# Will this change to a Trainium2 kernel pass its check?

The kernel runs 3 model parts in a row (qwen306, citri, f5) on the 8 cores of one Trainium2 chip. It is written with Tile and Bass and kept as a source tree under src/, which a build step joins into one file. The check builds it, runs it in the instruction-level simulator with the race detector on, and compares the outputs with a reference. The source before the change passes.

## The change

~~~diff
--- a/src/citri/conv.py
+++ b/src/citri/conv.py
@@ -17,11 +17,12 @@
     work = stat[:OWN, 8:20].rearrange("p (n s) -> p n s", s=6)
     row_stats(k, stat[:OWN, 0:2], halves, work)
     inv_sqrt(k, stat[:OWN, 2:3], stat[:OWN, 1:2], EPS)
+    filler(1)
     mean, scale, move = stat[:OWN, 0:1], stat[:OWN, 2:3], stat[:OWN, 3:4]
     low, high = halves
     nc.vector.scalar_tensor_tensor(move, mean, -1.0, scale, ALU.mult, ALU.mult)
     nc.vector.tensor_scalar(z[:, :384], low, mean, scale, ALU.subtract, ALU.mult)
     nc.scalar.activation(z[:, 384:], high, ACT.Identity, bias=move, scale=scale)
     features(k, B_HT, z, ht, lambda t: k.vec.col(name("g_a", b), t), lambda t: k.vec.col(name("b_a", b), t), "ht")
-    filler(1)
+    filler(2)
 
--- a/src/citri/entry.py
+++ b/src/citri/entry.py
@@ -42,13 +42,11 @@
     gone = sent(k)
     x.receive(0)
     f_mod.add_one(k)
-    q_ffn.rest(k, last_ones, range(3, 9))
-    f_rows.prepare(k)
-    q_ffn.rest(k, last_ones, range(9, 24))
+    f_rows.columns(k)
+    q_ffn.rest(k, last_ones, range(3, 20))
     x.close()
     before, after = neighbours(k, flat, 0)
     nc.vector.tensor_copy(xt[:, :, :HALO], before)
     nc.vector.tensor_copy(xt[:, :, HALO + OWN : WIDE], after)
-    q_ffn.end(k, last_ones)
-    k.stream.fill(2, gone)
+    return last_ones, gone
 
--- a/src/common/stream.py
+++ b/src/common/stream.py
@@ -2,7 +2,7 @@
 from src.common.types import BF16, P, row_bytes
 SLOT = 8192
 RUN = 1024
-SLOTS, EXTRA = 12, (4, 1, 1)
+SLOTS, EXTRA = 12, (4, 2)
 def plan(p, first, grown, shrunk, last):
     p.add("ring", [P, SLOT // 2], BF16, first, last, copies=SLOTS)
     for i, stages in enumerate(zip(grown, shrunk)):
--- a/src/f5/config.py
+++ b/src/f5/config.py
@@ -10,7 +10,7 @@
 COLS = ("core_a", "core_b", "hbm")
 SHARDS = {f"f5_{w}": (None, COLS) for w in ("w_q", "w_k", "w_v", "w_mod")} | {f"f5_{b}": (COLS,) for b in ("b_q", "b_k", "b_v", "b_mod")}
 WIDE = 3 * HEADS * HEAD
-B_MOD, B_SUM, B_ROWS, B_WIDE, B_TRIG, B_FOLD = 7, (3, 4), 2, (3, 4), (3, 4), (0, 1)
+B_MOD, B_SUM, B_ROWS, B_WIDE, B_TRIG, B_FOLD = 7, (3, 4), 2, (3, 4), (3, 4), (1, 2)
 B_QKV, B_SPREAD, B_TURN, B_VT, B_Y1 = (0, 1, 2), 6, (3, 4), 5, 7
 B_S, B_TOP, B_ST, B_PV, B_MIX = ((0, 1, 5, 7), (0, 1, 6, 0)), 7, (3, 4, 5, 2), (0, 1), 6
 B_PROJ, B_PAIR, B_H2, B_UP, B_HT, B_DOWN = (0, 1), 3, (2, 5), (4, 6), (3, 5), (0, 1)
--- a/src/f5/plan.py
+++ b/src/f5/plan.py
@@ -57,10 +57,11 @@
 DOWNS = (0, 2, 1, 3)
 def mod_loads():
     return [Load(f"f.mod{i}", "f5_w_mod", (512 * i, 512 * i + 512), (0, 768)) for i in range(2)]
+def qkv_loads():
+    return [Load("f.wqkv", parts=[Part(f"f5_w_{w}", (0, WIDTH), (0, 128), 128 * i) for i, w in enumerate("qkv")])]
 def loads():
     rows = (0, WIDTH)
-    out = [Load("f.wqkv", parts=[Part(f"f5_w_{w}", rows, (0, 128), 128 * i) for i, w in enumerate("qkv")])]
-    out += [Load(f"f.wo{i}", "f5_w_o", (512 * i, 512 * i + 512), rows) for i in range(2)]
+    out = [Load(f"f.wo{i}", "f5_w_o", (512 * i, 512 * i + 512), rows) for i in range(2)]
     out += [Load(f"f.up{i}", "f5_w_up", (256 * i, 256 * i + 256), (0, HIDDEN)) for i in range(4)]
     out += [Load(f"f.down{i}", "f5_w_down", (512 * i, 512 * i + 512), rows) for i in DOWNS]
     return out
--- a/src/f5/rows.py
+++ b/src/f5/rows.py
@@ -3,14 +3,18 @@
 from src.f5.config import B_ROWS, B_WIDE, HALF, KT, OWN
 from src.f5.mod import vector
 NAMES = ("gate2", "bias2", "gate5", "bias5")
-def prepare(k):
+def columns(k):
     nc, cols = k.nc, k.sb("f.cols")
     for i, (m, bias) in enumerate(((2, "f5_b_o"), (5, "f5_b_down"))):
         nc.vector.tensor_copy(cols[:, 16 * i : 16 * i + 8], vector(k, m))
         nc.vector.tensor_tensor(cols[:, 16 * i + 8 : 16 * i + 16], vector(k, m), k.vec.col(bias, 0, KT), ALU.mult)
-    ps, rows = k.bank(B_ROWS, [32, P], F32, "rows"), k.sb("f.rows")
-    nc.tensor.transpose(ps[:], cols[:], k.consts.ident32[:])
-    nc.gpsimd.memset(rows[:], 0.0)
+    k.nc.gpsimd.memset(k.sb("f.rows")[:], 0.0)
+def turn(k):
+    ps = k.bank(B_ROWS, [32, P], F32, "rows")
+    k.nc.tensor.transpose(ps[:], k.sb("f.cols")[:], k.consts.ident32[:])
+    return ps
+def split(k, ps):
+    nc, rows = k.nc, k.sb("f.rows")
     nc.vector.tensor_copy(rows[:32, 0, :], ps[:])
     nc.vector.tensor_tensor(rows[:32, 1, :], ps[:], rows[:32, 0, :], ALU.subtract)
 def pick(k, v):
--- a/src/qwen306/ffn.py
+++ b/src/qwen306/ffn.py
@@ -55,7 +55,6 @@
         for name in (f"q.{w}{j}{half}" for w in ("gate", "up") for half in range(2)):
             k.stream.done(name)
         k.stream.eager = False
-    k.stream.fill(3)
 def feed(k, ps, n, a, b):
     w = k.stream.take(f"q.down{n // 4}")[:, n % 4, a:b]
     return k.nc.tensor.matmul(ps[:], lhsT=k.sb("q.hidt", n // 4)[:, n % 4, :], rhs=w, start=n == 0, stop=n == 4 * BLOCKS - 1)
--- a/src/qwen306/pipeline.py
+++ b/src/qwen306/pipeline.py
@@ -18,12 +18,12 @@
     qkv.leave(k, 0, ps)
     boot.turn_rows(k)
     qkv.scales(k, 0)
-    qkv.turn_x(k, 2, B_XT[2])
+    k.stream.fill(SLOTS, qkv.turn_x(k, 2, B_XT[2]))
     ps = qkv.project(k, 1, B_EARLY[2])
     boot.turn_columns(k)
     qkv.row_square(k, 1)
     qkv.leave(k, 1, ps)
-    k.stream.fill(SLOTS, qkv.turn_x(k, 3, B_XT[0]))
+    qkv.turn_x(k, 3, B_XT[0])
     ps = qkv.project(k, 2, B_EARLY[0])
     qkv.rope(k, 0)
     qkv.scales(k, 1)
@@ -83,10 +83,9 @@
             step(k, j)
             if j == 1:
                 k.stream.grow(0)
-                k.stream.fill(3)
+                k.stream.fill(4)
             if j == 3:
                 k.stream.grow(1)
-                k.stream.grow(2)
                 proj.send_early(k, x)
         attn.turn_mix(k, TILES - 1)
         proj.send_late(k, x)
--- a/src/schedule.py
+++ b/src/schedule.py
@@ -42,7 +42,7 @@
     first, last = STAGES[0], STAGES[-1]
     consts.plan(p, first, last)
     vectors.plan(p, sheets, first, last)
-    stream.plan(p, first, ("q_attn", "q_late", "q_late"), ("q_ffn", "q_ffn", "c_1"), last)
+    stream.plan(p, first, ("q_attn", "q_late"), ("q_ffn", "q_ffn"), last)
     warm.plan(p, first, last)
     q_plan.buffers(p)
     c_plan.buffers(p)
@@ -56,7 +56,7 @@
         k.arena = Arena(make_plan(sheets), sbuf, psum)
         k.vec = vectors.Vectors(k, sheets)
         q, c = q_plan.loads(), [(c_plan.ups(b), c_plan.downs(b)) for b in range(2)]
-        loads = q[:4] + f_plan.mod_loads() + q[4:] + sum(c[0], []) + sum(c[1], []) + f_plan.loads()
+        loads = q[:4] + f_plan.mod_loads() + q[4:] + sum(c[0], []) + f_plan.qkv_loads() + sum(c[1], []) + f_plan.loads()
         k.stream = stream.Stream(k, loads)
         boot(k)
         f5(k, citri(k, qwen(k)))
@@ -96,26 +96,32 @@
     return x
 def citri(k, x):
     with k.tc.manual_schedule(engines={ENG.PE, ENG.Activation, ENG.DVE, ENG.Pool}):
-        c_entry.enter(k, x)
+        last_ones, gone = c_entry.enter(k, x)
         banks, wide = c_conv.open_banks(k), []
         c_conv.convolve(k, 0, banks, k.sb("c.xt"))
         for b in range(2):
             x = c_squeeze.open_exchange(k, b, [] if b else [q_out.arrivals(k)])
             c_squeeze.half_scale(k, b)
-            def filler(late):
-                if late == b == 0:
-                    wide.extend(f_rows.pick(k, v) for v in range(2))
-                    f_rows.leave(k, 0, wide[0])
-                    warm.hold(k, c_config.B_HT[0], 3)
-                elif b == 0:
-                    f_rows.leave(k, 1, wide[1])
-                elif not late:
-                    wide.append(f_rows.pick(k, 3))
-                    f_rows.leave(k, 3, wide[3])
-                    warm.hold(k, c_config.B_HT[0], 4)
-                else:
-                    f_fold.clear(k)
-                    c_squeeze.residual(k, gate, y)
+            def filler(step):
+                if step == 0 and b == 0:
+                    wide.append(f_rows.turn(k))
+                    q_ffn.rest(k, last_ones, range(20, 24))
+                    warm.hold(k, c_config.B_HT[1], 6)
+                elif step == 0:
+                    f_rows.leave(k, 2, f_rows.pick(k, 2))
+                    warm.hold(k, c_config.B_HT[0], 5)
+                elif step == 1 and b == 0:
+                    f_rows.split(k, wide[0])
+                    f_rows.leave(k, 0, f_rows.pick(k, 0))
+                elif step == 2:
+                    f_rows.leave(k, 2 * b + 1, f_rows.pick(k, 2 * b + 1))
+                    if b == 0:
+                        q_ffn.end(k, last_ones)
+                        k.stream.fill(4, gone)
+                    else:
+                        f_fold.clear(k)
+                        c_squeeze.residual(k, gate, y)
+                        f_fold.weights(k)
             c_conv.norm(k, b, banks, filler)
             if b == 0:
                 q_out.send(k, x)
@@ -126,16 +132,11 @@
             if b == 0:
                 moves, banks = f_fold.moves(k) + biases.moves(k, "f.bup", [("f5_b_up", 0)]), c_conv.open_banks(k)
                 c_conv.convolve(k, 1, banks, k.sb("c.xt"), last=False)
-                k.stream.fill(3, gone)
+                k.stream.fill(5, gone)
                 stream.burst(k, "small2", moves)
-                k.stream.fill(1)
-                wide.append(f_rows.pick(k, 2))
-                f_rows.leave(k, 2, wide[2])
+                warm.hold(k, c_config.B_HOLD, 3)
             else:
-                k.stream.shrink(2)
-                f_fold.weights(k)
-                f_fold.corrections(k)
-                f_fold.tables(k)
+                warm.hold(k, c_config.B_HOLD, 10)
             x.close()
             c_squeeze.pool(k, b)
             gate = c_squeeze.gate(k, b)
@@ -148,10 +149,12 @@
             c_squeeze.final(k, gate, y, tiles)
             f_entry.send(k, x, part)
         f_entry.note(k, x)
-        warm.hold(k, f_config.B_VT, 10)
         k.stream.fill(6, sent(k))
         c_out.share(k, x)
         f_qkv.preset(k)
+        f_fold.corrections(k)
+        f_fold.tables(k)
+        warm.hold(k, f_config.B_VT, 4)
     return x
 def f5(k, x):
     with k.tc.manual_schedule(engines={ENG.PE, ENG.Activation, ENG.DVE, ENG.SP, ENG.Pool}):
~~~

## Review

Nothing has been printed yet beyond the diff, which reworks the weight ring's extra slots, the load order and the place of the row and fold work. This look asks how src/common/stream.py places slots, grows and shrinks them, and what fill, take and done wait for.

~~~text
$ cat -n src/common/stream.py | sed -n '1,80p'
1	from src.common.order import wait_for
2	from src.common.types import BF16, P, row_bytes
3	SLOT = 8192
4	RUN = 1024
5	SLOTS, EXTRA = 12, (4, 1, 1)
6	def plan(p, first, grown, shrunk, last):
7	    p.add("ring", [P, SLOT // 2], BF16, first, last, copies=SLOTS)
8	    for i, stages in enumerate(zip(grown, shrunk)):
9	        p.add(f"ring.{i}", [P, SLOT // 2], BF16, *stages, copies=EXTRA[i])
10	def place_of(slot):
11	    if slot < SLOTS:
12	        return "ring", slot
13	    slot -= SLOTS
14	    for step, n in enumerate(EXTRA):
15	        if slot < n:
16	            return f"ring.{step}", slot
17	        slot -= n
18	class Part:
19	    def __init__(self, source, rows, cols, at=0):
20	        self.source, self.rows, self.cols, self.at = source, rows, cols, at
21	def split(source, rows, cols):
22	    cuts = [*range(cols[0], cols[1], RUN), cols[1]]
23	    return [Part(source, rows, (a, b), a - cols[0]) for a, b in zip(cuts, cuts[1:])]
24	class Load:
25	    def __init__(self, name, source=None, rows=None, cols=None, parts=None):
26	        self.name, self.parts = name, parts or split(source, rows, cols)
27	        rows = self.parts[0].rows
28	        self.shape = [P, (rows[1] - rows[0]) // P, sum(p.cols[1] - p.cols[0] for p in self.parts)]
29	        assert row_bytes(self.shape, BF16) <= SLOT, name
30	    def moves(self, tile, ins):
31	        for p in self.parts:
32	            (r0, r1), (c0, c1) = p.rows, p.cols
33	            yield tile[:, :, p.at : p.at + c1 - c0], ins[p.source][r0:r1, c0:c1].rearrange("(k p) c -> p k c", p=P)
34	class Stream:
35	    def __init__(self, k, loads):
36	        self.k, self.loads, self.next, self.freed, self.eager = k, loads, 0, set(), True
37	        self.free, self.usable, self.retired = list(range(SLOTS)), SLOTS, set()
38	        self.tiles, self.slots = {}, {}
39	        self.sems = [k.tc.alloc_semaphore(f"ring{i}") for i in range(SLOTS + sum(EXTRA))]
40	    def fill(self, count, after=None):
41	        while count and self.free and self.next < len(self.loads):
42	            load, slot = self.loads[self.next], self.free.pop(0)
43	            t = self.k.arena.fresh(*place_of(slot), load.shape)
44	            with self.k.tc.tile_critical(name=f"load_{load.name}", done={(self.sems[slot], 16 * len(load.parts)): [t]}) as section:
45	                for dst, src in load.moves(t, self.k.ins):
46	                    self.k.nc.sync.dma_start(dst, src).then_inc(self.sems[slot], 16)
47	            if after is not None:
48	                wait_for(self.k, section, after, "the wires carry an exchange until then")
49	                after = None
50	            self.tiles[load.name], self.slots[load.name] = t, slot
51	            self.next += 1
52	            count -= 1
53	    def take(self, name):
54	        return self.tiles[name]
55	    def done(self, name):
56	        assert name in self.tiles and name not in self.freed, name
57	        self.freed.add(name)
58	        if self.slots[name] not in self.retired:
59	            self.free.append(self.slots[name])
60	        if self.eager:
61	            self.fill(1)
62	    def grow(self, step):
63	        first = self.usable
64	        self.usable += EXTRA[step]
65	        self.free += range(first, self.usable)
66	    def shrink(self, step):
67	        first = SLOTS + sum(EXTRA[:step])
68	        self.retired |= set(range(first, first + EXTRA[step]))
69	        self.free = [s for s in self.free if s not in self.retired]
70	def burst(k, name, moves, engine=None, after=None, slot=None):
71	    tiles = []
72	    if slot is None and "late" not in k.bursts:
73	        k.bursts["late"] = k.tc.alloc_semaphore("burst")
74	    sem = k.bursts["late"] if slot is None else k.stream.sems[slot]
75	    for t, _, _ in moves:
76	        if not any(t is u for u in tiles):
77	            tiles.append(t)
78	    with k.tc.tile_critical(name=f"burst_{name}", done={(sem, 16 * len(moves)): tiles}) as section:
79	        for _, dst, src in moves:
80	            (engine or k.nc.sync).dma_start(dst, src).then_inc(sem, 16)
~~~

stream.py lines 40-69 showed a slot reused in free-list order, with one semaphore per slot and a DMA section per load; shrink only retires slots, leaving the arena stages to decide bytes. This look asks what order src/schedule.py gives the stages and the fills.

~~~text
$ cat -n src/schedule.py | sed -n '1,80p'
1	from src.citri import config as c_config
2	from src.citri import conv as c_conv
3	from src.citri import entry as c_entry
4	from src.citri import mlp as c_mlp
5	from src.citri import out as c_out
6	from src.citri import plan as c_plan
7	from src.citri import squeeze as c_squeeze
8	from src.common import biases, consts, stream, vectors, warm
9	from src.common.arena import Arena, Plan
10	from src.common.ctx import Ctx
11	from src.common.exchange import sent
12	from src.common.types import ACT, ENG
13	from src.f5 import attn as f_attn
14	from src.f5 import config as f_config
15	from src.f5 import entry as f_entry
16	from src.f5 import ffn as f_ffn
17	from src.f5 import fold as f_fold
18	from src.f5 import mod as f_mod
19	from src.f5 import out as f_out
20	from src.f5 import plan as f_plan
21	from src.f5 import proj as f_proj
22	from src.f5 import qkv as f_qkv
23	from src.f5 import rows as f_rows
24	from src.qwen306 import boot as q_boot
25	from src.qwen306 import config as q_config
26	from src.qwen306 import ffn as q_ffn
27	from src.qwen306 import out as q_out
28	from src.qwen306 import pipeline as q_pipeline
29	from src.qwen306 import plan as q_plan
30	from src.qwen306 import proj as q_proj
31	STAGES = ("q_boot", "q_attn", "q_late", "q_proj", "q_ffn", "c_0", "c_1", "f_in", "f_attn", "f_proj", "f_ffn", "f_out")
32	def make_sheets():
33	    one, two = vectors.Sheet("one", "q_proj"), vectors.Sheet("two", "q_proj")
34	    for b, sheet in enumerate((one, two)):
35	        for what, n in c_config.VECTORS:
36	            sheet.add(c_config.name(what, b), n)
37	    for v, n in f_config.VECTORS:
38	        two.add(v, n)
39	    return [one, two]
40	def make_plan(sheets):
41	    p = Plan(STAGES)
42	    first, last = STAGES[0], STAGES[-1]
43	    consts.plan(p, first, last)
44	    vectors.plan(p, sheets, first, last)
45	    stream.plan(p, first, ("q_attn", "q_late", "q_late"), ("q_ffn", "q_ffn", "c_1"), last)
46	    warm.plan(p, first, last)
47	    q_plan.buffers(p)
48	    c_plan.buffers(p)
49	    f_plan.buffers(p)
50	    p.pack()
51	    return p
52	def run(tc, ins, outs):
53	    k = Ctx(tc, ins, outs)
54	    k.sheets = sheets = make_sheets()
55	    with tc.sbuf_pool(name="arena", bufs=1) as sbuf, tc.psum_pool(name="banks", bufs=1) as psum:
56	        k.arena = Arena(make_plan(sheets), sbuf, psum)
57	        k.vec = vectors.Vectors(k, sheets)
58	        q, c = q_plan.loads(), [(c_plan.ups(b), c_plan.downs(b)) for b in range(2)]
59	        loads = q[:4] + f_plan.mod_loads() + q[4:] + sum(c[0], []) + sum(c[1], []) + f_plan.loads()
60	        k.stream = stream.Stream(k, loads)
61	        boot(k)
62	        f5(k, citri(k, qwen(k)))
63	def boot(k):
64	    with k.tc.manual_schedule(engines={ENG.SP, ENG.Pool, ENG.DVE}):
65	        warm.start(k)
66	        k.consts = consts.Consts(k)
67	        q_boot.load_gains(k)
68	        q_boot.load_x(k, range(1))
69	        q_boot.load_weights(k)
70	        q_boot.load_x(k, range(1, 2))
71	        q_boot.load_tables(k)
72	        q_boot.load_x(k, range(2, q_config.TILES))
73	        for j in range(q_config.TILES):
74	            k.nc.gpsimd.memset(k.sb("q.qkv", j)[:, 512:513], 1.0)
75	        for i, s in enumerate(k.sheets):
76	            k.vec.clear(s)
77	            stream.burst(k, s.name, k.vec.moves(s), slot=15 + i)
78	        k.pid_sync, k.pid_scalar = k.nc.sync.partition_id(), k.nc.scalar.partition_id()
79	        q_boot.load_own(k, k.pid_sync)
80	        k.pid_vector = k.nc.vector.partition_id()
~~~

schedule.py line 77 showed the two vector sheets bursting on the semaphores of ring slots 15 and 16. Hazard one: the new fill(4) may load slot 15 sooner. rest and end belong to the feed-forward of qwen. This look asks how src/qwen306/ffn.py frees its weights, sets eager off and feeds the down projection in rest and end.

~~~text
$ cat -n src/qwen306/ffn.py | sed -n '1,80p'
1	from src.common.line import Line
2	from src.common.types import ACT, ALU, BF16, F32, P
3	from src.qwen306.config import B_DOWN, B_GATE, B_HID, B_UP, KT, PARTS
4	BLOCKS = 6
5	class Steps:
6	    def __init__(self):
7	        self.gate, self.up, self.act, self.hid, self.turn, self.copy = ([0] * BLOCKS for _ in range(6))
8	        self.fill = 0
9	def before(steps, j):
10	    return steps[j] if j >= 0 else 0
11	def open_banks(k):
12	    return [[k.bank(bank, [P, 512], F32, name) for bank in banks] for name, banks in (("gate", B_GATE), ("up", B_UP))]
13	def begin(k, banks, steps):
14	    for n in steps:
15	        name, i = ("gate", "up")[n // 4], n % 4
16	        w = k.stream.take(f"q.{name}00")[:, i, :512]
17	        k.nc.tensor.matmul(banks[n // 4][0][:], lhsT=k.sb("q.h2t")[:, i, :], rhs=w, start=i == 0, stop=False)
18	def run(k, banks, filler, read):
19	    nc, s, done = k.nc, Steps(), {}
20	    pe, act, dve = Line(k, "pe", nc.tensor), Line(k, "act", nc.scalar), Line(k, "dve", nc.vector)
21	    (gate, up), x1, y0 = banks, k.sb("q.x1"), k.sb("q.y0")
22	    turned = [k.bank(B_HID[j], [P, 4, P], BF16, "hidt") for j in range(2)]
23	    sums = [k.bank(B_DOWN[n], [P, b - a], F32, "down") for n, (a, b) in enumerate(PARTS[:2])]
24	    with k.tc.tile_critical(name="ffn", done=done):
25	        for j in range(BLOCKS):
26	            project(k, j, s, pe, act, dve, gate[j % 2], up[j % 2])
27	            if j:
28	                turn(k, j - 1, s, pe, act, dve, turned[(j - 1) % 2])
29	            written, last = filler(j)
30	            s.fill = dve.step(last)
31	            done.setdefault(dve.at(s.fill), []).extend(written)
32	        for n, (a, b) in enumerate(PARTS[:2]):
33	            for block in range(BLOCKS):
34	                if n == 0 and block == 2:
35	                    turn(k, BLOCKS - 1, s, pe, act, dve, turned[(BLOCKS - 1) % 2])
36	                if n == 0:
37	                    pe.until(act, s.copy[block])
38	                for i in range(4):
39	                    last = feed(k, sums[n], 4 * block + i, a, b)
40	            at = pe.step(last)
41	            dve.until(pe, at)
42	            out = dve.step(nc.vector.tensor_tensor(y0[:, a:b], sums[n][:], x1[:, a:b], ALU.add))
43	        for j in range(BLOCKS // 2):
44	            done.setdefault(pe.at(s.up[2 * j + 1]), []).extend(weights(k, j))
45	        for j in range(BLOCKS):
46	            done.setdefault(act.at(s.copy[j]), []).append(k.sb("q.hidt", j))
47	        done.setdefault(pe.at(s.turn[-1]), []).extend([k.sb("q.h2t"), k.sb("q.hid", 0), k.sb("q.hid", 1)])
48	        done.setdefault(act.at(s.copy[-1]), []).extend(gate + turned)
49	        done.setdefault(dve.at(s.fill), []).extend(up + [k.sb("q.act", 0), k.sb("q.act", 1), k.sb("q.stat2"), k.consts.ident] + read)
50	        done.setdefault(pe.at(at), []).extend([k.sb("q.hidt", j) for j in range(BLOCKS)] + [k.stream.take(f"q.down{j}") for j in range(BLOCKS)])
51	        done.setdefault(dve.at(out), []).extend(sums + [x1, y0])
52	    k.stream.shrink(0)
53	    k.stream.shrink(1)
54	    for j in range(BLOCKS // 2):
55	        for name in (f"q.{w}{j}{half}" for w in ("gate", "up") for half in range(2)):
56	            k.stream.done(name)
57	        k.stream.eager = False
58	    k.stream.fill(3)
59	def feed(k, ps, n, a, b):
60	    w = k.stream.take(f"q.down{n // 4}")[:, n % 4, a:b]
61	    return k.nc.tensor.matmul(ps[:], lhsT=k.sb("q.hidt", n // 4)[:, n % 4, :], rhs=w, start=n == 0, stop=n == 4 * BLOCKS - 1)
62	def open_rest(k):
63	    return k.bank(B_DOWN[2], [P, PARTS[2][1] - PARTS[2][0]], F32, "rest")
64	def rest(k, ps, steps):
65	    for n in steps:
66	        feed(k, ps, n, *PARTS[2])
67	def end(k, ps):
68	    a, b = PARTS[2]
69	    k.nc.vector.tensor_tensor(k.sb("q.y0")[:, a:b], ps[:], k.sb("q.x1")[:, a:b], ALU.add)
70	    for j in range(BLOCKS):
71	        k.stream.done(f"q.down{j}")
72	def weights(k, j):
73	    return [k.stream.take(f"q.{w}{j}{half}") for w in ("gate", "up") for half in range(2)]
74	def project(k, j, s, pe, act, dve, gate, up):
75	    nc, h, scale = k.nc, k.sb("q.h2t"), k.sb("q.stat2")[:, 3:4]
76	    a, hid = k.sb("q.act", j % 2), k.sb("q.hid", j % 2)
77	    col = slice(512 * (j % 2), 512 * (j % 2) + 512)
78	    pe.until(dve, before(s.hid, j - 2))
79	    for ps, name, steps in ((gate, f"q.gate{j // 2}", s.gate), (up, f"q.up{j // 2}", s.up)):
80	        for i in range(0 if j else KT // 2, KT):
~~~

ffn.py lines 52-58 showed both shrinks, then frees, with eager off after four names; down weights are freed in end, line 71. For hazard one, this look asks the order of turn, grow and fill in pipeline.py.

~~~text
$ cat -n src/qwen306/pipeline.py | sed -n '76,110p'
76	def run(k):
77	    k.turn_st = 0
78	    with k.tc.manual_schedule(engines={ENG.PE, ENG.Activation, ENG.DVE, ENG.Pool}):
79	        prologue(k)
80	    x = proj.open_exchange(k)
81	    with k.tc.manual_schedule(engines={ENG.PE, ENG.Activation, ENG.DVE, ENG.Pool}):
82	        for j in range(TILES):
83	            step(k, j)
84	            if j == 1:
85	                k.stream.grow(0)
86	                k.stream.fill(3)
87	            if j == 3:
88	                k.stream.grow(1)
89	                k.stream.grow(2)
90	                proj.send_early(k, x)
91	        attn.turn_mix(k, TILES - 1)
92	        proj.send_late(k, x)
93	        for i, sheet in enumerate(k.sheets):
94	            k.vec.turn(sheet, B_ST[i])
95	        warm.table(k, ACT.Silu)
96	        f_mod.condition(k)
97	        proj.spread_gain(k)
98	        warm.hold(k, B_QKV, 6)
99	        f_mod.modulate(k)
100	        warm.hold(k, B_QKV, 4)
101	        gone = left(k, k.sb("q.mix")[0:1, 0, FIRST_B : FIRST_B + 1])
102	        x.close()
103	    k.stream.fill(SLOTS, gone)
104	    return gone
~~~

Hazard one is now concrete: fill(4) puts a load on slot 15 before vec.turn, line 94. Row columns, transpose and split become separate steps in the diff. This look asks how src/f5/rows.py picks and leaves rows, on which banks and engines.

~~~text
$ cat -n src/f5/rows.py | sed -n '1,40p'
1	from src.common.matmul import accumulate
2	from src.common.types import ACT, ALU, F32, P
3	from src.f5.config import B_ROWS, B_WIDE, HALF, KT, OWN
4	from src.f5.mod import vector
5	NAMES = ("gate2", "bias2", "gate5", "bias5")
6	def prepare(k):
7	    nc, cols = k.nc, k.sb("f.cols")
8	    for i, (m, bias) in enumerate(((2, "f5_b_o"), (5, "f5_b_down"))):
9	        nc.vector.tensor_copy(cols[:, 16 * i : 16 * i + 8], vector(k, m))
10	        nc.vector.tensor_tensor(cols[:, 16 * i + 8 : 16 * i + 16], vector(k, m), k.vec.col(bias, 0, KT), ALU.mult)
11	    ps, rows = k.bank(B_ROWS, [32, P], F32, "rows"), k.sb("f.rows")
12	    nc.tensor.transpose(ps[:], cols[:], k.consts.ident32[:])
13	    nc.gpsimd.memset(rows[:], 0.0)
14	    nc.vector.tensor_copy(rows[:32, 0, :], ps[:])
15	    nc.vector.tensor_tensor(rows[:32, 1, :], ps[:], rows[:32, 0, :], ALU.subtract)
16	def pick(k, v):
17	    ps = k.bank(B_WIDE[v % len(B_WIDE)], [P, HALF], F32, "wide")
18	    for t in range(KT):
19	        pick = k.consts.ident[:, 8 * v + t : 8 * v + t + 1].to_broadcast([P, OWN])
20	        s, col = t // 4, slice(t % 4 * P, t % 4 * P + P)
21	        accumulate(k.nc, ps[OWN * s : OWN * s + OWN, col], [(pick, k.sb("f.rows")[:, i, :]) for i in range(2)])
22	    return ps
23	def leave(k, v, ps):
24	    k.nc.scalar.activation(k.sb(f"f.{NAMES[v]}")[:], ps[:], ACT.Copy)
~~~

The config line in the diff gives B_ROWS 2 and B_WIDE 3 and 4. For the semaphore of hazard one, this look asks where Tile documents a done semaphore.

~~~text
$ grep -rnE 'tile_critical|done=|same semaphore|alloc_semaphore|several sections|offset=' docs
(library or docs, not printed)
~~~

The docs grep pointed to docs/trainium-docs/programming-models/02-tile.md, lines 135-173 for done values and lines 48-65 for offset tiles. This look asks who orders a second section that shares a semaphore with the unmet waits of the first.

~~~text
$ cat -n docs/trainium-docs/programming-models/02-tile.md | sed -n '135,173p'
(library or docs, not printed)
~~~

This look asks what Tile does when a tile is read after another tile at its bytes was written or traced.

~~~text
$ cat -n docs/trainium-docs/programming-models/02-tile.md | sed -n '46,92p'
(library or docs, not printed)
~~~

02-tile.md line 157 says that in a section with done= an increment on a listed semaphore waits for the previous section's count (increments from other cores are excepted, line 174), closing the semaphore part of hazard one; line 48 says of tiles placed by offset that the first write to one is held back until each tile written before it on the same bytes has been used for the last time. q_ffn.rest holds bank B_DOWN[2] longer after the change. This look asks for the constants and banks of src/qwen306/config.py.

~~~text
$ grep -rnE = src/qwen306/config.py
1:TOKENS, WIDTH, HIDDEN = 1024, 1024, 3072
2:HEADS, HEAD = 2, 128
3:TILES, KT = TOKENS // 128, WIDTH // 128
4:FIRST_B, LEN_B, LEN_A = 384, 80, 48
5:SCALE, EPS = 0.088388348, 1e-6
6:COLS = ("core_a", "core_b", "hbm")
7:SHARDS = {"qwen306_w_q": (None, COLS), "qwen306_w_k": (None, COLS), "qwen306_w_v": (None, COLS)}
8:B_S, B_ST, B_PV, B_QKV, B_TURN = 0, (2, 3, 4), 5, 6, 7
9:B_XT, B_EARLY = (2, 3, 4), (6, 0, 1)
10:B_PROJ, B_H2, B_GATE, B_UP, B_HID, B_DOWN = (6, 7), (4, 5), (0, 2), (1, 3), (4, 5), (6, 7, 3)
11:PARTS = ((0, 512), (512, 768), (768, 1024))
~~~

In citri's norm the diff puts filler step 1 after inv_sqrt and step 2 after features. This look asks at which points src/citri/conv.py calls filler and what engine order results.

~~~text
$ cat -n src/citri/conv.py | sed -n '1,60p'
1	from src.citri.config import B_HT, B_U, EPS, KT, OWN, TAPS, name
2	from src.common.norms import inv_sqrt, row_stats
3	from src.common.turned import features
4	from src.common.types import ACT, ALU, F32, P
5	def open_banks(k):
6	    return [k.bank(bank, [P, 3, P], F32, "u") for bank in B_U]
7	def convolve(k, b, banks, wide, first=True, last=True):
8	    diag = k.sb(f"c.diag{b}")
9	    for t in (0, 3, 1, 4, 2, 5):
10	        for j in range(TAPS):
11	            start, stop = first and t % 3 == 0 and j == 0, last and t % 3 == 2 and j == TAPS - 1
12	            k.nc.tensor.matmul(banks[t // 3][:, t % 3, :], lhsT=wide[:, t, j : j + P], rhs=diag[:, j * KT + t, :], start=start, stop=stop)
13	def norm(k, b, banks, filler):
14	    halves = [ps[:OWN].rearrange("p a c -> p (a c)") for ps in banks]
15	    filler(0)
16	    nc, z, ht, stat = k.nc, k.sb(f"c.z{b}"), k.sb(f"c.ht{b}"), k.sb(f"c.stat{b}")
17	    work = stat[:OWN, 8:20].rearrange("p (n s) -> p n s", s=6)
18	    row_stats(k, stat[:OWN, 0:2], halves, work)
19	    inv_sqrt(k, stat[:OWN, 2:3], stat[:OWN, 1:2], EPS)
20	    mean, scale, move = stat[:OWN, 0:1], stat[:OWN, 2:3], stat[:OWN, 3:4]
21	    low, high = halves
22	    nc.vector.scalar_tensor_tensor(move, mean, -1.0, scale, ALU.mult, ALU.mult)
23	    nc.vector.tensor_scalar(z[:, :384], low, mean, scale, ALU.subtract, ALU.mult)
24	    nc.scalar.activation(z[:, 384:], high, ACT.Identity, bias=move, scale=scale)
25	    features(k, B_HT, z, ht, lambda t: k.vec.col(name("g_a", b), t), lambda t: k.vec.col(name("b_a", b), t), "ht")
26	    filler(1)
~~~

config.py line 10 puts q_ffn's rest in bank 3 and f5/config.py line 13 gives B_WIDE bank 3 too; conv.py line 25 places features between steps 1 and 2, so pick(0) precedes end. Hazard two is this bank. This look asks on which engines features in src/common/turned.py transposes and applies its columns.

~~~text
$ grep -rnE . src/common/turned.py
1:from src.common.matmul import flip
2:from src.common.types import ACT, ALU, P
3:def features(k, banks, rows, out, gain, bias, name):
4:    tiles = out.shape[1]
5:    half = tiles // 2
6:    for n, bank in enumerate(banks):
7:        first = n * half
8:        ps = flip(k, bank, [rows[:, t * P : (t + 1) * P] for t in range(first, first + half)], P, name)
9:        for i in range(half):
10:            t = first + i
11:            if n:
12:                k.nc.scalar.activation(out[:, t, :], ps[:, i, :], ACT.Identity, bias=bias(t), scale=gain(t))
13:            else:
14:                k.nc.vector.tensor_scalar(out[:, t, :], ps[:, i, :], gain(t), bias(t), ALU.mult, ALU.add)
~~~

The lines so far leave open how flip and accumulate issue their matrix instructions. This look asks whether src/common/matmul.py keeps accumulate and flip on the tensor engine, which decides whether pick(0) stands before the transposes of features there.

~~~text
$ cat -n src/common/matmul.py | sed -n '1,20p'
1	from src.common.types import BF16
2	def accumulate(nc, out, pairs):
3	    for i, (lhs, rhs) in enumerate(pairs):
4	        nc.tensor.matmul(out, lhsT=lhs, rhs=rhs, start=i == 0, stop=i == len(pairs) - 1)
5	def flip(k, bank, blocks, width, name="flip"):
6	    p = blocks[0].shape[0]
7	    ps = k.bank(bank, [width, len(blocks), p], BF16, name)
8	    for i, b in enumerate(blocks):
9	        k.nc.tensor.transpose(ps[:, i, :], b, k.consts.ident[:p, :p])
10	    return ps
~~~

The last lines showed features taking its first flip to nc.vector.tensor_scalar, with flip and accumulate both on nc.tensor. That settles the bank 3 order as a cycle. Does the check stop on the bank 3 cycle?

## Verdict

1. The change leaves q_ffn's "rest" tile unread until end at filler step 2 of block 0; entry.py line 52 ended it before convolve. open_rest (ffn.py line 63) places it in B_DOWN[2], bank 3 (config.py line 10).
2. Filler step 1 now calls pick(0), which takes B_WIDE[0], also bank 3 (f5/config.py line 13, rows.py lines 17-21). By 02-tile.md line 48 its first matmul waits for the last use of "rest": end's vector tensor_tensor (ffn.py line 69).
3. Between steps 1 and 2, conv.py line 25 runs features. Its first flip transposes on nc.tensor behind pick(0); nc.vector.tensor_scalar (turned.py line 14) reads that flip and stands ahead of end. The tensor engine waits for end, end for the vector queue, that queue for the flip. manual_schedule likely keeps traced order, so this is a cycle.
4. Slot 15's semaphore, shared by sheet one and now loaded by fill(4) before vec.turn, is closed: in a section with done=, 02-tile.md line 157 makes an increment on a listed semaphore wait for the previous section's count (line 174 excepts increments from other cores).
5. The bank 3 cycle weighs most.

Forecast: deadlock.

## The check

~~~text
tile_stack_qwen306_citri_f5.py: 46 modules, 1844 lines
E   concourse.bass_interp.DeadlockException: Deadlock detected!
E   Tile ring_6_284_2326 (needed by I-4777, InstRemoteWaitInc from src/common/stream.py:44) is waiting for a slot of tag 'ring_6_284' (without tag= or offset=, a tile's tag is its name) of pool 'arena' (bufs=1); live tiles on the bytes of that tag's free slots: ring_6_235_1711.
E   Tile ring_7_337_2808 (needed by I-4809, InstRemoteWaitInc from src/common/stream.py:44) is waiting for a slot of tag 'ring_7_337' (without tag= or offset=, a tile's tag is its name) of pool 'arena' (bufs=1); live tiles on the bytes of that tag's free slots: ring_7_236_1717.
E   Tile ring_8_338_2813 (needed by I-4814, InstRemoteWaitInc from src/common/stream.py:44) is waiting for a slot of tag 'ring_8_338' (without tag= or offset=, a tile's tag is its name) of pool 'arena' (bufs=1); live tiles on the bytes of that tag's free slots: ring_8_237_1723.
E   Tile ring_9_339_2818 (needed by I-4819, InstRemoteWaitInc from src/common/stream.py:44) is waiting for a slot of tag 'ring_9_339' (without tag= or offset=, a tile's tag is its name) of pool 'arena' (bufs=1); live tiles on the bytes of that tag's free slots: ring_9_238_1729.
E   Tile ring_10_340_2824 (needed by I-4824, InstRemoteWaitInc from src/common/stream.py:44) is waiting for a slot of tag 'ring_10_340' (without tag= or offset=, a tile's tag is its name) of pool 'arena' (bufs=1); live tiles on the bytes of that tag's free slots: ring_10_260_1903.
E   Tile ring_11_341_2830 (needed by I-4829, InstRemoteWaitInc from src/common/stream.py:44) is waiting for a slot of tag 'ring_11_341' (without tag= or offset=, a tile's tag is its name) of pool 'arena' (bufs=1); live tiles on the bytes of that tag's free slots: ring_11_261_1908.
E   Tile ring_1_342_2836 (needed by I-4834, InstRemoteWaitInc from src/common/stream.py:44) is waiting for a slot of tag 'ring_1_342' (without tag= or offset=, a tile's tag is its name) of pool 'arena' (bufs=1); live tiles on the bytes of that tag's free slots: ring_1_263_1920.
E   Tile wide_254_1847 (needed by I-1848, InstMatmult from src/common/matmul.py:4) is waiting for a slot of tag 'wide_254' (without tag= or offset=, a tile's tag is its name) of pool 'banks' (bufs=1); live tiles on the bytes of that tag's free slots: rest_240_1739.
E   If tiles on the same bytes must be live at the same time, give one of them other bytes, for example with offset= or a larger ring window.
Core 0 deadlocked waiting for tile slot ring_6_284_2326 (space=SB, bytes=786432, tag=Some("ring_6_284_arena_95")) in I-4777
Core 0 deadlocked waiting for tile slot ring_7_337_2808 (space=SB, bytes=1048576, tag=Some("ring_7_337_arena_95")) in I-4809
Core 0 deadlocked waiting for tile slot ring_8_338_2813 (space=SB, bytes=1048576, tag=Some("ring_8_338_arena_95")) in I-4814
Core 0 deadlocked waiting for tile slot ring_9_339_2818 (space=SB, bytes=1048576, tag=Some("ring_9_339_arena_95")) in I-4819
Core 0 deadlocked waiting for tile slot ring_10_340_2824 (space=SB, bytes=1048576, tag=Some("ring_10_340_arena_95")) in I-4824
Core 0 deadlocked waiting for tile slot ring_11_341_2830 (space=SB, bytes=1048576, tag=Some("ring_11_341_arena_95")) in I-4829
Core 0 deadlocked waiting for tile slot ring_1_342_2836 (space=SB, bytes=1048576, tag=Some("ring_1_342_arena_95")) in I-4834
Core 0 deadlocked waiting for tile slot wide_254_1847 (space=PSUM, bytes=262144, tag=Some("wide_254_banks_98")) in I-1848
(cores stuck: [0]; every core's waits and its program are in check.log)
1 failed
~~~

## Finding the cause

The answer is yes: the build stops with wide_254 waiting for rest_240, the bank 3 cycle, and the ring tiles waiting behind it. This look asks whether check.log gives waits or addresses for f_shift, f_trig, f_pairs or f_note.

~~~text
$ grep -rnE 'f_shift|f_pairs|f_trig|f_note|f_qx|f_kx|rest_240|wide_254' check.log
11876:Core 0 deadlocked waiting for tile slot wide_254_1847 (space=PSUM, bytes=262144, tag=Some("wide_254_banks_98")) in instruction I-1848
14033:I-2333:  SP DMACopy out=[sym_ap(f_trig_0_275_2267)] in=[sym_ap(f5_cos)] queue=qSPDynamicHW mode=Copy oob_is_err=True cce_op=AluOpType.bypass single_packet=False ant_dge_precooked=True  update:S[burst]+=16 layer=timed_kernel
14034:I-2334:  SP DMACopy out=[sym_ap(f_trig_0_275_2267)] in=[sym_ap(f5_sin)] queue=qSPDynamicHW mode=Copy oob_is_err=True cce_op=AluOpType.bypass single_packet=False ant_dge_precooked=True  update:S[burst]+=16 layer=timed_kernel
15486:E   Tile wide_254_1847 (needed by I-1848, InstMatmult from src/common/matmul.py:4) is waiting for a slot of tag 'wide_254' (without tag= or offset=, a tile's tag is its name) of pool 'banks' (bufs=1); live tiles on the bytes of that tag's free slots: rest_240_1739.
~~~

The same message names the wide tile of B_WIDE. If that bank set is to leave bank 3, each user of it matters. This look asks for each line in src that names B_WIDE, B_FOLD, B_ROWS or B_HID.

~~~text
$ grep -rnE 'B_WIDE|B_FOLD|B_ROWS|B_HID\b|B_DOWN\b' src
src/citri/config.py:7:B_XT, B_U, B_HT, B_HID, B_Y, B_SE, B_HOLD = 7, (0, 1), (2, 6), (3, 4, 0, 1), (5, 7), 6, 2
src/citri/mlp.py:1:from src.citri.config import B_HID, B_Y, HT, KT, OWN
src/citri/mlp.py:6:GROUP = HT // len(B_HID)
src/citri/mlp.py:12:    outs = [k.sb(f"c.hid{b}", g) for g in range(len(B_HID))]
src/citri/mlp.py:13:    thin.layer(k, f"c_up{b}", B_HID, outs, pairs, ACT.Gelu_apprx_tanh, [ht, k.sb(f"c.bup{b}"), k.consts.ones, *weights])
src/qwen306/config.py:10:B_PROJ, B_H2, B_GATE, B_UP, B_HID, B_DOWN = (6, 7), (4, 5), (0, 2), (1, 3), (4, 5), (6, 7, 3)
src/qwen306/ffn.py:3:from src.qwen306.config import B_DOWN, B_GATE, B_HID, B_UP, KT, PARTS
src/qwen306/ffn.py:22:    turned = [k.bank(B_HID[j], [P, 4, P], BF16, "hidt") for j in range(2)]
src/qwen306/ffn.py:23:    sums = [k.bank(B_DOWN[n], [P, b - a], F32, "down") for n, (a, b) in enumerate(PARTS[:2])]
src/qwen306/ffn.py:62:    return k.bank(B_DOWN[2], [P, PARTS[2][1] - PARTS[2][0]], F32, "rest")
src/f5/config.py:13:B_MOD, B_SUM, B_ROWS, B_WIDE, B_TRIG, B_FOLD = 7, (3, 4), 2, (3, 4), (3, 4), (1, 2)
src/f5/config.py:16:B_PROJ, B_PAIR, B_H2, B_UP, B_HT, B_DOWN = (0, 1), 3, (2, 5), (4, 6), (3, 5), (0, 1)
src/f5/rows.py:3:from src.f5.config import B_ROWS, B_WIDE, HALF, KT, OWN
src/f5/rows.py:13:    ps = k.bank(B_ROWS, [32, P], F32, "rows")
src/f5/rows.py:21:    ps = k.bank(B_WIDE[v % len(B_WIDE)], [P, HALF], F32, "wide")
src/f5/fold.py:3:from src.f5.config import B_FOLD, B_TRIG, HEAD, HEADS, KIN, KT, ORDER, TILES, TOKENS, WIDE
src/f5/fold.py:41:    bias, sums = (k.bank(b, [P, WIDE], F32, "fold") for b in B_FOLD)
src/f5/ffn.py:3:from src.f5.config import B_DOWN, B_HT, B_UP, HALF, HIDDEN, OWN, PIECES, READY
src/f5/ffn.py:42:    downs = [k.bank(bank, [P, b - a], F32, "ff") for bank, (a, b) in zip(B_DOWN, PIECES)]
~~~

The same message leaves open what takes bank 3 after the fillers, since config.py of citri lists bank 3 in B_HID. This look asks in what order src/citri/mlp.py takes its banks and reads its weights.

~~~text
$ cat -n src/citri/mlp.py | sed -n '1,40p'
1	from src.citri.config import B_HID, B_Y, HT, KT, OWN
2	from src.common import thin
3	from src.common.biases import per_feature
4	from src.common.matmul import accumulate
5	from src.common.types import ACT, F32, P
6	GROUP = HT // len(B_HID)
7	def up(k, b):
8	    ht, weights = k.sb(f"c.ht{b}"), [k.stream.take(f"c.up{b}{i}") for i in range(3)]
9	    def pairs(m):
10	        col = slice(m * P, (m + 1) * P)
11	        return [per_feature(k, f"c.bup{b}", col, OWN)] + [(weights[t // 2][:, t % 2, col], ht[:, t, :]) for t in range(KT)]
12	    outs = [k.sb(f"c.hid{b}", g) for g in range(len(B_HID))]
13	    thin.layer(k, f"c_up{b}", B_HID, outs, pairs, ACT.Gelu_apprx_tanh, [ht, k.sb(f"c.bup{b}"), k.consts.ones, *weights])
14	    for i in range(3):
15	        k.stream.done(f"c.up{b}{i}")
16	def down(k, b, each):
17	    hid, out = lambda m: k.sb(f"c.hid{b}", m // GROUP)[:, m % GROUP, :], []
18	    for half, bank in enumerate(B_Y):
19	        out.append(k.bank(bank, [P, KT // 2, OWN], F32, "y"))
20	        for i in range(KT // 2):
21	            col = slice((3 * half + i) * P, (3 * half + i + 1) * P)
22	            pairs = [(k.stream.take(f"c.down{b}{m // 4}")[:, m % 4, col], hid(m)) for m in range(HT)]
23	            accumulate(k.nc, out[half][:, i, :], [per_feature(k, f"c.bdown{b}", col, OWN)] + pairs)
24	        each(half, out[half])
25	    for i in range(3):
26	        k.stream.done(f"c.down{b}{i}")
27	    return out
~~~

check.log line 11876 shows the first matmul of wide_254 waiting on its slot, and it gave no wait for f_shift, f_pairs or f_note. rows.py line 21 is the one user of B_WIDE besides its import; mlp.py line 13 takes bank 3 after the fillers. Does the kernel pass once the wide rows stay in bank 4?

The message names wide_254 waiting for rest_240. The rest tile of q_ffn lies in bank 3 (B_DOWN[2]) from open_rest until the vector add in end, which the change moved from citri's entry to filler step 2 of block 0. Step 1 of the same block calls pick(0), and B_WIDE[0] is bank 3 as well, so that matmul waits for the add. On the vector engine the tensor_scalar instructions of features stand ahead of the add, and they read transposes that stand behind pick(0) on the tensor engine. The cycle is closed, and the ring tiles in the message wait behind it. The move of end set it off. With B_WIDE holding bank 4 alone, pick(0) has no such wait, and pick(1) waits for the activation of leave(0), issued earlier.

~~~diff
--- a/src/f5/config.py
+++ b/src/f5/config.py
@@ -10,7 +10,7 @@
 COLS = ("core_a", "core_b", "hbm")
 SHARDS = {f"f5_{w}": (None, COLS) for w in ("w_q", "w_k", "w_v", "w_mod")} | {f"f5_{b}": (COLS,) for b in ("b_q", "b_k", "b_v", "b_mod")}
 WIDE = 3 * HEADS * HEAD
-B_MOD, B_SUM, B_ROWS, B_WIDE, B_TRIG, B_FOLD = 7, (3, 4), 2, (3, 4), (3, 4), (1, 2)
+B_MOD, B_SUM, B_ROWS, B_WIDE, B_TRIG, B_FOLD = 7, (3, 4), 2, (4,), (3, 4), (1, 2)
 B_QKV, B_SPREAD, B_TURN, B_VT, B_Y1 = (0, 1, 2), 6, (3, 4), 5, 7
 B_S, B_TOP, B_ST, B_PV, B_MIX = ((0, 1, 5, 7), (0, 1, 6, 0)), 7, (3, 4, 5, 2), (0, 1), 6
 B_PROJ, B_PAIR, B_H2, B_UP, B_HT, B_DOWN = (0, 1), 3, (2, 5), (4, 6), (3, 5), (0, 1)
~~~

The bank 3 cycle should be gone and no message should name rest and wide together. The kernel likely passes. The open risk is that f.shift, f.trig or f.pairs shares bytes with a stage f_in tile, which would show as a second tile slot deadlock naming one of them.

~~~text
tile_stack_qwen306_citri_f5.py: 46 modules, 1844 lines
Relative error of output 0 in the simulator: 3.091e-03
Relative error of output 1 in the simulator: 3.609e-03
Relative error of output 2 in the simulator: 4.512e-03
1 passed
~~~

## Why

The rest tile of src/qwen306/ffn.py lies in bank 3 (B_DOWN[2]) until the vector add in end. The change moved end to filler step 2 of block 0, while step 1 calls pick(0), whose wide tile took bank 3 through B_WIDE[0]. Between them, features traces transposes on the tensor engine behind pick(0), and vector tensor_scalar instructions that read the first of these ahead of end. So pick(0) waited for end, and end for pick(0). The build stopped with wide_254 waiting for rest_240; the messages name that wait, and the rest of the loop follows from the listings. Setting B_WIDE to bank 4 alone, the sole edit, made the check pass.

In these runs, pick(0) was refused when it took rest's bank ahead of end with features between them, and held when end came first, as before the change, or when pick(0) took bank 4.

Read before the verdict: src/common/stream.py:1-80, src/schedule.py:1-80, src/qwen306/ffn.py:1-80, src/qwen306/pipeline.py:76-110, src/f5/rows.py:1-40, docs/trainium-docs/programming-models/02-tile.md:135-173, docs/trainium-docs/programming-models/02-tile.md:46-92, src/citri/conv.py:1-60, src/common/matmul.py:1-20.
